# Will this change to a Trainium2 kernel pass its check?

The kernel runs 3 model parts in a row (bertb, ebf, cerebras) on the 8 cores of one Trainium2 chip. It is written with Tile and Bass and kept as a source tree under src/, which a build step joins into one file. The check builds it, runs it in the instruction-level simulator with the race detector on, and compares the outputs with a reference. The source before the change passes.

## The change

~~~diff
--- a/src/bertb/attend.py
+++ b/src/bertb/attend.py
@@ -31,15 +31,15 @@
     nc.vector.wait_ge(att["mx"], 3 * g + 3)
     if g >= 8:
         nc.vector.wait_ge(att["rw"], g - 7)
-    softmax.neg_max(nc, k.t["nm"][0:m, g % 8 : g % 8 + 1], k.t["pm"][0:m, 3 * g % 12 : 3 * g % 12 + 3], att["nm"])
+    softmax.neg_max(nc, k.t["nm"][0:m, g % 8, 64:65], k.t["pm"][0:m, 3 * g % 12 : 3 * g % 12 + 3], att["nm"])
 def turn(k, c, u):
     nc, att = k.nc, k.s.att
     m, g = units(c)[u][1], unit0(c) + u
     nc.tensor.wait_ge(att["nm"], g + 1)
     if u == 0 and c >= 2:
         nc.tensor.wait_ge(att["mv"], c - 1)
-    row = k.arena.bank(mix_bank(c), 1, m, 128 * u, row0=64)
-    nc.tensor.matmul(row, k.t["nm"][0:m, g % 8 : g % 8 + 1], k.t["ident"][0:m, 0:m], start=True, stop=True).then_inc(att["rw"], 1)
+    rows = k.arena.bank(mix_bank(c), 128, m, 128 * u)
+    nc.tensor.matmul(rows, k.t["nm"][0:m, g % 8], k.t["ident"][0:m, 0:m], start=True, stop=True).then_inc(att["rw"], 1)
 def row_copy(k, c):
     head, q0, nq = CHUNKS[c]
     k.nc.scalar.wait_ge(k.s.att["rw"], unit0(c + 1))
--- a/src/bertb/attend_order.py
+++ b/src/bertb/attend_order.py
@@ -29,6 +29,7 @@
     nc.vector.wait_ge(s.pe, n.pe)
     for edge in (slice(0, 4), slice(T - SEG0 + 4, T - SEG0 + 12)):
         nc.vector.memset(k.t["mixa"][:, edge], 0.0)
+    y.wait(nc.vector, project.columns(k, y))
     for j, piece in enumerate(PIECES[:EARLY]):
         run(k, (attend.score, *piece))
         if j % 2:
--- a/src/bertb/ffn.py
+++ b/src/bertb/ffn.py
@@ -111,10 +111,12 @@
             op = accumulate(k.nc, halves(k, i, DOWN[i])[b], [(t["hidT"][:, h, COLS[i]], part)], start=False, stop=h == 23)
         if h == 23 or (i == 0 and h % 6 == 5):
             y.up("pe", op)
-    def run(self, late_pads):
+    def run(self, late_pads, following):
         k, y, self.late_pads = self.k, self.y, late_pads
         for step, i, h in FLOW[3:]:
-            if step in ("project", "turn"):
+            if step == "next":
+                following()
+            elif step in ("project", "turn"):
                 getattr(self, step)(i)
             else:
                 getattr(self, step)(i, h)
--- a/src/bertb/plan.py
+++ b/src/bertb/plan.py
@@ -20,7 +20,6 @@
         ("own", [120, 2, D], BF16, 67136),
         ("gm_bm", [120, 2, D], BF16, 70208),
         ("pm", [128, 12], F32, 73280),
-        ("nm", [128, 16], BF16, 73344),
         ("bkq", [128, 3], F32, 73376),
         ("y0a", [128, 384], BF16, 73568),
         ("y0b", [120, D], BF16, 75104),
@@ -30,6 +29,7 @@
         ("mixa", [64, PAD - SEG0 + 4], BF16, 4096),
         ("send", [128, 8, LOC], BF16, 6688),
         ("rinv", [64, 512], F32, 9632),
+        ("nm", [128, 8, 128], BF16, 11712),
     ]
     ffn = [
         ("zhat1", [120, D], BF16, 13824),
@@ -43,6 +43,7 @@
     return hid | A.table(arena, A.WORK, A.END, first + over_xs + ffn)
 PROJECT_AT = 20
 TURN_AT, UP_AT = 16, 20
+NEXT_AT = 18
 BESIDE = 12
 def flow():
     out = [("vec", 1, 0), ("project", 1, 0), ("turn", 1, 0)]
@@ -54,12 +55,12 @@
         if x >= UP_AT:
             out += up0[(x - UP_AT) * BESIDE // (48 - UP_AT) : (x - UP_AT + 1) * BESIDE // (48 - UP_AT)]
     for h in range(24):
-        out += up0[BESIDE + h : BESIDE + h + 1] + [("down", 0, h)]
+        out += [("next", 0, 0)] * (h == NEXT_AT) + up0[BESIDE + h : BESIDE + h + 1] + [("down", 0, h)]
     return out
 def raises(step, tile, h):
     if step == "down":
         return int(h % 24 == 23 if tile else h % 6 == 5)
-    return {"vec": 3, "project": 1 + tile, "turn": 2, "up": 1}[step]
+    return {"vec": 3, "project": 1 + tile, "turn": 2, "next": 2, "up": 1}[step]
 PE_PROJECT, PE_ATTEND, PE_VEC = 1, 18, 21
 FLOW, AFTER = flow(), {}
 PE_END = PE_VEC
--- a/src/bertb/project.py
+++ b/src/bertb/project.py
@@ -29,11 +29,13 @@
         tile(k, y, tiles, i)
     heads = {"row": select(k, y, k.t["rows0"][0:1, B_KQV : B_KQV + 576].rearrange("p (i c) -> p i c", i=3), ("row", 48))}
     heads["k"] = select(k, y, k.t["wkqv"][:, 0], ("wk", 32))
+    warm(k, 6, 4)
     columns = biases(k, y, heads["row"])
     heads["q"] = select(k, y, k.t["wkqv"][:, 1], ("wq", 32))
     for engine in (k.nc.scalar, k.nc.vector):
         y.wait(engine, columns)
     chunk(k, y, tiles, 0, 0, heads["k"])
+    warm(k, 6, 3)
     chunk(k, y, tiles, 0, 1, heads["q"])
     for i in range(4, 10):
         tile(k, y, tiles, i)
@@ -126,6 +128,9 @@
     nc.gpsimd.tensor_tensor(halves[0], halves[0], halves[1], ALU.add).then_inc(s.pool, 1)
     nc.gpsimd.memset(k.t["send"][64:128], 0.0).then_inc(s.pool, 1)
     return n._replace(pool=n.pool + 7)
+def columns(k, y):
+    k.nc.vector.wait_ge(k.s.pe, PE_ATTEND)
+    return y.up("dve", k.nc.vector.memset(k.t["nm"][:], 0.0))
 def windows(tensor, first, width):
     rows, cols = tensor.shape
     return bass.AP(tensor, first, [[cols, rows], [32, 24], [1, width]])
--- a/src/ebf/attend.py
+++ b/src/ebf/attend.py
@@ -61,24 +61,26 @@
     def taps(self, g):
         self.done["taps", g] = conv.taps(self.k, self.y, g, 7, self.done["bank7"])
     def project(self, g):
-        self.done["project"] = conv.project(self.k, self.y, g, 7, self.done["bank7"])
+        self.done["project", g] = conv.project(self.k, self.y, g, 7, self.done["bank7"])
     def local(self, g):
-        if g in (0, 1, 2):
+        if g < 3:
             self.done["bank7"] = conv.gate(self.k, self.y, g, 7, self.done["taps", g])
-        elif g == 3:
-            self.done["bank7"] = conv.local(self.k, self.y, 0, 7, self.done["project"])
-    def begin(self, queries, bank4):
-        self.bank4 = bank4
+        elif g < 5:
+            self.done["bank7"] = conv.local(self.k, self.y, g - 3, 7, self.done["project", g - 3])
+    def begin(self, queries, bank4, gained):
+        self.bank4, self.done["bank7"] = bank4, gained
         self.y.wait(self.k.nc.tensor, queries)
         self.score(0)
+        self.taps(0)
         tables.load(self.k, tables.LOG_EXP)
         self.bias(0)
         self.bias(1)
         self.exponential(0)
     def run(self, gained):
         k, y, t = self.k, self.y, self.k.t
-        self.done["bank7"] = gained
-        steps = iter(ATTEND[1:])
+        self.local(0)
+        y.wait(k.nc.tensor, gained)
+        steps = iter(ATTEND[2:])
         for p in range(HEADS // 2 + 1):
             if 0 < p < HEADS // 2:
                 self.bias(2 * p)
@@ -91,7 +93,8 @@
             elif p:
                 self.copy(2 * p - 2)
                 self.copy(2 * p - 1)
-            self.local(p - 1)
+            if p:
+                self.local(p)
             if p < HEADS // 2:
                 self.exponential(2 * p + 1)
             for step, i in steps:
--- a/src/ebf/gate.py
+++ b/src/ebf/gate.py
@@ -72,10 +72,10 @@
         else:
             y.up("act", nc.scalar.activation(out=out, in_=src, func=ACT.Identity, bias=bias[c], scale=gain[c]))
     return y.at("dve"), y.at("pool"), y.at("act")
-def edges(k, y, gained):
-    t = k.t
+def edges(k, y, gained, chunks):
+    u, par = k.t["uT"][:, chunks], k.t["par"]
     y.wait(k.nc.vector, *gained)
     for side, edge in ((2, slice(0, 4)), (3, slice(LOC - 4, LOC))):
-        y.up("dve", k.nc.vector.tensor_scalar(t["uT"][:, :, edge], t["uT"][:, :, edge], t["par"][:, side : side + 1], None, ALU.mult))
+        y.up("dve", k.nc.vector.tensor_scalar(u[:, :, edge], u[:, :, edge], par[:, side : side + 1], None, ALU.mult))
     return y.at("dve")
 
--- a/src/ebf/hand.py
+++ b/src/ebf/hand.py
@@ -8,7 +8,6 @@
     nc.gpsimd.wait_ge(s.tx, 64)
     nc.gpsimd.wait_ge(s.dve, n.dve)
     nc.gpsimd.wait_ge(s.act, n.act)
-    exchange.gather(k, k.dram["y1_all"][:, :], x, "seg2", "R p f -> S (R p) f")
     norm.stats(nc, s, n.dve, halves(x), t["stat"], m, 0, EPS, t["par"], [(s.dve, n.dve), (s.act, n.act)])
     norm.apply(nc, s, n.dve + 4, n.pool + 1, t["xhat3"][:], x, t["stat"], m, 0)
     return n._replace(dve=n.dve + 5, pool=n.pool + 1)
@@ -26,5 +25,6 @@
     nc.gpsimd.wait_ge(s.dve, n.dve + 1)
     to, mine = t["hand_all"][:].rearrange("p r c q -> p r (c q)"), t["hand_own"][:].rearrange("p c q -> p (c q)")
     exchange.gather(k, to, mine, "hand", "R p f -> S p R f")
+    exchange.gather(k, k.dram["y1_all"][:, :], t["y1"][0:m, :], "seg2", "R p f -> S (R p) f")
     return n._replace(dve=n.dve + 1, pe=n.pe + 1)
 
--- a/src/ebf/merge.py
+++ b/src/ebf/merge.py
@@ -2,7 +2,7 @@
 from src.common.mm import accumulate, cols, pair
 from src.common.types import ACT, ALU
 from src.common.vec import column
-from src.ebf import conv, taps
+from src.ebf import taps
 from src.ebf.config import LOC, MID, OWN, near
 from src.ebf.plan import B_MERGE
 def project(k, y):
@@ -21,7 +21,6 @@
     taps.merge(k, y, 8, 12)
     y.wait(nc.scalar, turned[1])
     copied.append(y.up("act", nc.scalar.copy(flat(1), k.arena.bank16(1, 128, 3 * LOC))))
-    conv.local(k, y, 1, 5, conv.project(k, y, 1, 5, copied[0]))
     stream.arrived(nc.tensor, k.s, w)
     y.wait(nc.tensor, *copied)
     done = []
--- a/src/ebf/plan.py
+++ b/src/ebf/plan.py
@@ -5,20 +5,19 @@
 from src.common.types import BF16, F32
 from src.ebf.config import D, LOC, MID, OWN
 def attend_flow():
-    out = [("score", 0)]
+    out, local = [("score", 0), ("taps", 0)], [("taps", 1), ("taps", 2), ("project", 0), ("project", 1)]
     for p in range(6):
         out += [("product", 2 * p - 2)] * (p > 0) + [("turn", 2 * p)] + [("score", p + 1)] * (p < 5)
-        out += [(("taps", p), ("project", 0))[p == 3]] * (p < 4) + [("product", 2 * p - 1)] * (p > 0) + [("turn", 2 * p + 1)]
+        out += local[p : p + 1] + [("product", 2 * p - 1)] * (p > 0) + [("turn", 2 * p + 1)]
     return out + [("product", 10), ("product", 11)]
-PE_NORM = before.PE_END
-PE_KEYS = PE_NORM + 2
+PE_KEYS = before.PE_END
 PE_GATE = PE_KEYS + 8
 PE_QUERIES = PE_GATE + 27
 PE_ATTEND = PE_QUERIES + 6
 ATTEND = attend_flow()
 AFTER = {step: PE_ATTEND + i + 1 for i, step in enumerate(ATTEND)}
 PE_PROJECT = PE_ATTEND + len(ATTEND)
-PE_MERGE = PE_PROJECT + 9
+PE_MERGE = PE_PROJECT + 8
 PE_NORM_M = PE_MERGE + 5
 PE_UP = PE_NORM_M + 3
 PE_DOWN = PE_UP + 12
@@ -88,7 +87,7 @@
         bias(1),
     ]
     for b in range(2):
-        out.append(Unit(f"ebf_out{b}", [128, 6, D], by_chunks(rows("out", D * b, D * b + D), 3), PE_PROJECT + 3))
+        out.append(Unit(f"ebf_out{b}", [128, 6, D], by_chunks(rows("out", D * b, D * b + D), 3), AFTER["project", 1]))
     out.append(Unit("ebf_o", [128, 6, D], by_chunks(w("o", 0, D), 3), PE_MERGE))
     for b in range(2):
         out.append(Unit(f"ebf_merge{b}", [128, 6, D], by_chunks(rows("merge", D * b, D * b + D), 3), PE_NORM_M))
--- a/src/schedule.py
+++ b/src/schedule.py
@@ -37,8 +37,7 @@
             pid = consts.index(k)
             k.u.update(stream.place(arena, bertb_plan.units(ins) + ebf_plan.units(ins, dram["pbpad"], pid) + cer_plan.units(ins, pid)))
             first += [u.tensor[:] for u in k.u.values()]
-            n = bertb(k, pid)
-            n = ebf(k, n, pid)
+            n = ebf(k, *bertb(k, pid), pid)
         store(nc, tc, pid, [(outs[0][:, :], dram["y0"][:, :])])
         last = [x[:] for name, x in late.items() if name != "y2_all0"] + [t[name][:] for name in cer_plan.FROM_BEFORE]
         last += [u.tensor[:] for u in k.u.values() if u.name.startswith("cerebras")] + [arena.psum[:], dram["y1_all"][:]]
@@ -81,9 +80,12 @@
     stream.load(nc, s, units[2:upto])
     nc.sync.wait_ge(s.keys, exchange.ARRIVED)
     stream.load(nc, s, units[upto:])
-    flow.run(x1_pads)
-    n = norms.norm_m1(k, y.n, [bertb_plan.AFTER["down", 1, x] for x in (23, 47)])
-    return taps.select(k, n)
+    marks = []
+    def following():
+        y.n = taps.select(k, norms.norm_m1(k, y.n, [bertb_plan.AFTER["down", 1, x] for x in (23, 47)]))
+        marks.extend(norm_in.emit(k, y))
+    flow.run(x1_pads, following)
+    return y, marks
 def early_loads(k, pid):
     early = [u for u in k.u.values() if not u.after]
     step = lambda lo, hi: stream.load(k.nc, k.s, early[lo:hi])
@@ -98,10 +100,8 @@
     cer_load.columns(k, pid)
     load.own_last(k, pid)
     step(8, 11)
-def ebf(k, n, pid):
-    y = Tally(k, n)
-    h_a, h_g = norm_in.emit(k, y)
-    keys, values = ebf_project.keys_values(k, y, h_a)
+def ebf(k, y, normed, pid):
+    keys, values = ebf_project.keys_values(k, y, normed[0])
     ready = y.n.dve
     ebf_project.send(k, y, keys, values)
     n = y.n
@@ -117,9 +117,9 @@
     queries = y.at("act")
     gained = gate.gains(k, y, scaled)
     attention = ebf_attend.Attention(k, y, rows)
-    attention.begin(queries, scaled)
+    attention.begin(queries, scaled, gate.edges(k, y, gained[:1], slice(0, 7)))
     taps.late_pads(k, y, gained)
-    attention.run(gate.edges(k, y, gained))
+    attention.run(gate.edges(k, y, gained, slice(7, 12)))
     exchange.grant(k, "hand_free", dve=y.n.dve)
     output.send(k, y.n)
     y.n = cer_load.zero(k, y.n)
~~~

## Review

The change moves nm to a padded [128, 8, 128] tile, and moves the normalisation into the flow. Where do nm, rinv and the over_xs tiles lie in the arena, and what else covers bytes 11712 to 13760?

~~~text
$ cat -n src/bertb/plan.py | sed -n '1,80p'
1	from concourse import bass
2	from src.bertb.config import D, HALF, LOC, SEG0, T, WIDE
3	from src.common import arena as A
4	from src.common.stream import Unit, by_chunks
5	from src.common.types import BF16, F32
6	PAD = T + 8
7	def tensors(arena):
8	    first = [
9	        ("xs", [128, 10, D], BF16, 0),
10	        ("xT", [128, 6, PAD], BF16, 15360),
11	        ("wkqv", [128, 3, 6, 192], BF16, 30816),
12	        ("ka", [128, T], BF16, 42336),
13	        ("kb", [128, T], BF16, 44896),
14	        ("qa", [128, T], BF16, 47456),
15	        ("qbn", [64, PAD], BF16, 50016),
16	        ("qb", [128, 8 * HALF], BF16, 52608),
17	        ("vab", [128, 10, 2, 128], BF16, 54080),
18	        ("recv", [128, 8, WIDE], BF16, 59200),
19	        ("rows0", [128, 2112], BF16, 62272),
20	        ("own", [120, 2, D], BF16, 67136),
21	        ("gm_bm", [120, 2, D], BF16, 70208),
22	        ("pm", [128, 12], F32, 73280),
23	        ("nm", [128, 16], BF16, 73344),
24	        ("bkq", [128, 3], F32, 73376),
25	        ("y0a", [128, 384], BF16, 73568),
26	        ("y0b", [120, D], BF16, 75104),
27	    ]
28	    over_xs = [
29	        ("pt", [128, 4, 512], BF16, 0),
30	        ("mixa", [64, PAD - SEG0 + 4], BF16, 4096),
31	        ("send", [128, 8, LOC], BF16, 6688),
32	        ("rinv", [64, 512], F32, 9632),
33	    ]
34	    ffn = [
35	        ("zhat1", [120, D], BF16, 13824),
36	        ("gm_bm0", [128, 2, 384], BF16, 33856),
37	        ("x1T", [128, 6, WIDE], BF16, 55616),
38	        ("tmp1", [120, D], F32, 57920),
39	        ("tmp0", [128, 384], F32, 62752),
40	        ("zhat0", [128, 384], BF16, 67136),
41	    ]
42	    hid = A.table(arena, A.DIAG, A.WORK, [("hidT", [128, 24, WIDE], BF16, 21504)])
43	    return hid | A.table(arena, A.WORK, A.END, first + over_xs + ffn)
44	PROJECT_AT = 20
45	TURN_AT, UP_AT = 16, 20
46	BESIDE = 12
47	def flow():
48	    out = [("vec", 1, 0), ("project", 1, 0), ("turn", 1, 0)]
49	    up0 = [("up", 0, h) for h in range(24)]
50	    for h in range(24):
51	        out += [("project", 0, 0)] * (h == PROJECT_AT) + [("up", 1, h)]
52	    for x in range(48):
53	        out += [("turn", 0, 0)] * (x == TURN_AT) + [("down", 1, x)]
54	        if x >= UP_AT:
55	            out += up0[(x - UP_AT) * BESIDE // (48 - UP_AT) : (x - UP_AT + 1) * BESIDE // (48 - UP_AT)]
56	    for h in range(24):
57	        out += up0[BESIDE + h : BESIDE + h + 1] + [("down", 0, h)]
58	    return out
59	def raises(step, tile, h):
60	    if step == "down":
61	        return int(h % 24 == 23 if tile else h % 6 == 5)
62	    return {"vec": 3, "project": 1 + tile, "turn": 2, "up": 1}[step]
63	PE_PROJECT, PE_ATTEND, PE_VEC = 1, 18, 21
64	FLOW, AFTER = flow(), {}
65	PE_END = PE_VEC
66	for item in FLOW:
67	    PE_END += raises(*item)
68	    AFTER[item] = PE_END
69	ATT = {"sc": 48, "mx": 48, "nm": 16, "rw": 16, "rc": 5, "st": 50, "ex": 50, "av": 50, "mv": 5}
70	B_KQV, B_O, B_DOWN = 0, 576, 1344
71	def units(ins):
72	    wo, up, down = ins["bertb_w_o"], ins["bertb_w_up"], ins["bertb_w_down"]
73	    lo, hi = slice(0, 64), slice(64, 128)
74	    out = []
75	    for h in range(2):
76	        a = bass.AP(wo, 128 * h * D, [[D, 64], [192 * D, 4], [1, D]])
77	        b = bass.AP(wo, 64 * D, [[D, 64], [192 * D, 4], [1, D]])
78	        out.append(Unit(f"bertb_wo{h}", [128, 4, D], [(lo, a), (hi, b)], AFTER["project", 0, 0]))
79	    for b in range(4):
80	        src = up[:, 768 * b : 768 * b + 768].rearrange("(k p) n -> p k n", p=128)
~~~

The listing of plan.py has nm at 73344 before the change; the diff places it at bytes 11712 to 13760 inside xs (0 to 15360), past rinv's end at 11680 and before zhat1 at 13824; the memset is before the first score pieces. Which reads of xs in project.py come before PE_ATTEND?

~~~text
$ cat -n src/bertb/project.py | sed -n '1,80p'
1	from concourse import bass
2	from src.bertb.config import HALF, HEAD, SEG0, T
3	from src.bertb.plan import B_KQV, PE_ATTEND
4	from src.common import tables
5	from src.common.mm import accumulate, warm
6	from src.common.tally import Tally
7	from src.common.types import ACT, ALU, U32
8	CHUNKS = ((0, 512), (512, 512), (1024, 256))
9	ON_ACT = (1, 3, 5, 7)
10	def frames(k, n):
11	    nc, s, t = k.nc, k.s, k.t
12	    nc.gpsimd.wait_ge(s.pool, n.pool)
13	    for name in ("qa", "ka", "kb", "qb"):
14	        nc.gpsimd.memset(t[name][64:128, :], 0.0).then_inc(s.pool, 1)
15	    nc.gpsimd.wait_ge(s.pool, n.pool + 4)
16	    for head in range(2):
17	        nc.gpsimd.memset(t["vab"][:, :, head, HEAD:], 1.0).then_inc(s.pool, 1)
18	    nc.gpsimd.wait_ge(s.pool, n.pool + 6)
19	    for name in ("ka", "kb"):
20	        nc.gpsimd.memset(t[name][64:65, :], 1.0).then_inc(s.pool, 1)
21	    return n._replace(pool=n.pool + 8)
22	def emit(k, n):
23	    y = Tally(k, n)
24	    tables.load(k, tables.LOG_EXP)
25	    k.nc.tensor.wait_ge(k.s.pool, 4)
26	    warm(k, 6, 5)
27	    tiles = {}
28	    for i in range(4):
29	        tile(k, y, tiles, i)
30	    heads = {"row": select(k, y, k.t["rows0"][0:1, B_KQV : B_KQV + 576].rearrange("p (i c) -> p i c", i=3), ("row", 48))}
31	    heads["k"] = select(k, y, k.t["wkqv"][:, 0], ("wk", 32))
32	    columns = biases(k, y, heads["row"])
33	    heads["q"] = select(k, y, k.t["wkqv"][:, 1], ("wq", 32))
34	    for engine in (k.nc.scalar, k.nc.vector):
35	        y.wait(engine, columns)
36	    chunk(k, y, tiles, 0, 0, heads["k"])
37	    chunk(k, y, tiles, 0, 1, heads["q"])
38	    for i in range(4, 10):
39	        tile(k, y, tiles, i)
40	    chunk(k, y, tiles, 1, 0)
41	    select(k, y, k.t["wkqv"][:, 2], ("wv", 32))
42	    chunk(k, y, tiles, 1, 1)
43	    chunk(k, y, tiles, 2, 0)
44	    chunk(k, y, tiles, 2, 1)
45	    assert y.n.pe == PE_ATTEND
46	    return y.n
47	def select(k, y, w, arrived):
48	    rows, i, _ = w.shape
49	    k.nc.vector.wait_ge(k.s.first[arrived[0]], arrived[1])
50	    mask = k.t["par"][0:rows, 0:1].bitcast(U32).unsqueeze(1).broadcast_to([rows, i, 64])
51	    y.wait(k.nc.vector, y.at("dve"))
52	    return y.up("dve", k.nc.vector.copy_predicated(w[:, :, 0:64], mask, w[:, :, 128:192]))
53	def biases(k, y, row):
54	    nc, t = k.nc, k.t
55	    y.wait(nc.tensor, row)
56	    for j in range(2):
57	        op = nc.tensor.matmul(
58	            k.arena.bank(7, 128, 1, j), t["rows0"][:, B_KQV + 192 * j : B_KQV + 192 * j + 128], t["ones"][:, 0:1], start=True, stop=True
59	        )
60	    y.wait(nc.vector, y.up("pe", op))
61	    y.up("dve", nc.vector.tensor_copy(t["bkq"][:, 0:2], k.arena.bank(7, 128, 2)))
62	    return y.up("dve", nc.vector.tensor_scalar(t["bkq"][:, 2:3], k.arena.bank(7, 128, 1, 1), 0.125, None, ALU.mult))
63	def tile(k, y, tiles, i):
64	    nc, t = k.nc, k.t
65	    bank = i % 4
66	    nc.tensor.wait_ge(k.s.first[f"x{i // 2}"], 16)
67	    if i >= 4:
68	        y.wait(nc.tensor, tiles[i - 4])
69	    for c in range(6):
70	        op = nc.tensor.transpose(k.arena.bank16(bank, 128, 128, 128 * c), t["xs"][:, i, 128 * c : 128 * c + 128], t["ident"][:])
71	    there = y.up("pe", op)
72	    src = k.arena.bank16(bank, 128, 768).rearrange("p (c q) -> p c q", c=6)
73	    dst = t["xT"][:, :, 128 * i : 128 * i + 128]
74	    if i in ON_ACT:
75	        y.wait(nc.scalar, there)
76	        tiles[i] = y.up("act", nc.scalar.copy(dst, src))
77	    else:
78	        y.wait(nc.vector, there)
79	        tiles[i] = y.up("dve", nc.vector.tensor_copy(dst, src))
80	def chunk(k, y, tiles, c, j, weights=None):
~~~

How does src/bertb/ffn.py emit its steps, and which PSUM banks do they use around down step 18 of tile 0, where the next step is inserted?

~~~text
$ cat -n src/bertb/ffn.py | sed -n '1,80p'
1	from src.bertb import norms
2	from src.bertb.config import LOC, WIDE
3	from src.bertb.plan import AFTER, ATT, B_DOWN, B_O, FLOW, PE_END
4	from src.common import hidden, stream, vec
5	from src.common.mm import accumulate, cols, pair
6	from src.common.types import ACT
7	from src.common.vec import column
8	from src.ebf import taps
9	COLS = (slice(0, 64), slice(64, WIDE))
10	TOKENS = (slice(0, 64), slice(64, LOC))
11	PROJECT, UP, DOWN = (1, 0), ((3, 5, 0, 2), (3, 4, 5, 0)), (4, 6)
12	EARLY = 6
13	def halves(k, i, bank):
14	    if i:
15	        return [pair(k.arena, bank, 128)[:, b] for b in range(2)]
16	    return [k.arena.bank(bank, 64, 384, row0=64 * b) for b in range(2)]
17	def pads(k, y):
18	    y.wait(k.nc.gpsimd, y.at("pool"))
19	    for name in ("recv", "hidT"):
20	        y.up("pool", k.nc.gpsimd.memset(k.t[name][:, :, LOC:], 0.0))
21	def late_pads(k, y):
22	    y.wait(k.nc.gpsimd, (k.s.pe, AFTER["turn", 1, 0]))
23	    return [y.up("pool", k.nc.gpsimd.memset(ap, 0.0)) for ap in (k.t["x1T"][:, :, LOC:], k.t["rows1"][:])]
24	class Flow:
25	    def __init__(self, k, y, pads):
26	        self.k, self.y, self.pads, self.free, self.there, self.bias = k, y, pads, {}, {}, cols(k.t["vec"], column("bertb_b_up"), 24)
27	    def beside(self):
28	        k, y = self.k, self.y
29	        out = {35: [self.vec], 37: [lambda: self.residual(1)], 42: [lambda: self.project(1)]}
30	        for c in range(EARLY):
31	            out.setdefault(36 + c, []).append(lambda c=c: taps.gate(k, y, c, c + 1))
32	        return out
33	    def vec(self):
34	        k, y = self.k, self.y
35	        k.nc.tensor.wait_ge(k.s.att["mx"], ATT["mx"])
36	        y.n = vec.transpose(k.nc, k.s, y.n, k.arena, k.t["vec_rows"], k.t["ident"], k.t["vec"], 2)
37	        self.free[2] = y.at("dve")
38	        taps.query_bias(k, y)
39	    def residual(self, i):
40	        k, t = self.k, self.k.t
41	        k.nc.tensor.wait_ge(k.s.first["own"], 64)
42	        k.nc.tensor.wait_ge(k.s.first["rows0"], 32)
43	        rows, m = ((64, 64), (120, 128))[i]
44	        for b, ps in enumerate(halves(k, i, PROJECT[i])):
45	            accumulate(k.nc, ps, [(t["ident"][0:rows, 0:m], t["own"][0:rows, i, 384 * b : 384 * b + 384])], stop=False)
46	        for b, ps in enumerate(halves(k, i, PROJECT[i])):
47	            accumulate(k.nc, ps, [(t["ones"][:, 0:m], t["rows0"][:, B_O + 384 * b : B_O + 384 * b + 384])], start=False, stop=False)
48	    def project(self, i):
49	        k, y, t = self.k, self.y, self.k.t
50	        wo = [k.u[f"bertb_wo{h}"] for h in range(2)]
51	        if i:
52	            for w in wo:
53	                stream.arrived(k.nc.tensor, k.s, w)
54	            y.wait(k.nc.tensor, self.pads)
55	        else:
56	            self.residual(0)
57	        for sem in (("mix0b", "mix0c"), ("mix0a",))[i]:
58	            k.nc.tensor.wait_ge(k.s.rx[sem], 16)
59	        marks, ps = [], halves(k, i, PROJECT[i])
60	        for r, b in [(r, b) for b in range(2) for r in range(8)] if i else [(r, b) for r in range(8) for b in range(2)]:
61	            w = wo[r % 2].tensor[:, r // 2, 384 * b : 384 * b + 384]
62	            op = accumulate(k.nc, ps[b], [(t["recv"][:, r, COLS[i]], w)], start=False, stop=r == 7)
63	            if r == 7 and (i or b):
64	                marks.append(y.up("pe", op))
65	        self.there["normed", i] = norms.norm_a1(k, y, marks) if i else norms.norm_a0(k, y)
66	    def turn(self, i):
67	        k, y = self.k, self.y
68	        self.there["x1T", i] = (norms.turn0, norms.turn1)[i](k, y, self.there["normed", i])
69	        self.free[2] = self.there["x1T", i][0]
70	        if i:
71	            self.free |= dict.fromkeys((3, 4, 5), (k.s.att["ex"], ATT["ex"]))
72	            self.free[0] = self.there["normed", 1][1]
73	    def up(self, i, h):
74	        k, y, t = self.k, self.y, self.k.t
75	        w = k.u[f"bertb_up{h // 6}"]
76	        if h == 0:
77	            y.wait(k.nc.tensor, *self.there["x1T", i])
78	        if i and h % 6 == 0:
79	            stream.arrived(k.nc.tensor, k.s, w)
80	        bank = UP[i][h % 4]
~~~

Which lines of ffn.py follow line 80, including the down step and the run method that the change edits?

~~~text
$ cat -n src/bertb/ffn.py | sed -n '81,150p'
81	        ps = k.arena.bank(bank, 128, (64, 120)[i])
82	        weights = lambda c: w.tensor[:, c, 128 * (h % 6) : 128 * (h % 6) + 128]
83	        pairs = [(weights(c), t["x1T"][:, c, TOKENS[i]]) for c in range(6)]
84	        hidden.chunk(k, ps, pairs, self.free[bank], y.n.pe + 1, t["hidT"][:, h, TOKENS[i]], ACT.Gelu_apprx_tanh, self.bias[h])
85	        y.add(pe=1, act=1)
86	        self.free[bank] = self.there["hid", i, h] = y.at("act")
87	    def down_bias(self, i):
88	        k, t = self.k, self.k.t
89	        m = (64, 128)[i]
90	        if i:
91	            k.nc.tensor.wait_ge(k.s.att["mv"], ATT["mv"])
92	            self.y.wait(k.nc.tensor, self.late_pads)
93	        else:
94	            self.y.wait(k.nc.tensor, self.free[DOWN[0]])
95	        for b, ps in enumerate(halves(k, i, DOWN[i])):
96	            accumulate(k.nc, ps, [(t["ones"][:, 0:m], t["rows0"][:, B_DOWN + 384 * b : B_DOWN + 384 * b + 384])], stop=False)
97	        for c in range(3):
98	            for b, ps in enumerate(halves(k, i, DOWN[i])):
99	                accumulate(k.nc, ps[:, 128 * c : 128 * c + 128], [(t["x1T"][:, 3 * b + c, COLS[i]], t["ident"][:])], start=False, stop=False)
100	    def down(self, i, h):
101	        k, y, t = self.k, self.y, self.k.t
102	        if h == 0:
103	            self.down_bias(i)
104	        each, h = ([h // 24] if i else [0, 1]), h % 24
105	        w = k.u[f"bertb_down{h // 6}"]
106	        if each == [0] and h % 6 == 0:
107	            stream.arrived(k.nc.tensor, k.s, w)
108	        y.wait(k.nc.tensor, self.there["hid", i, h])
109	        for b in each:
110	            part = w.tensor[:, h % 6, 384 * b : 384 * b + 384]
111	            op = accumulate(k.nc, halves(k, i, DOWN[i])[b], [(t["hidT"][:, h, COLS[i]], part)], start=False, stop=h == 23)
112	        if h == 23 or (i == 0 and h % 6 == 5):
113	            y.up("pe", op)
114	    def run(self, late_pads):
115	        k, y, self.late_pads = self.k, self.y, late_pads
116	        for step, i, h in FLOW[3:]:
117	            if step in ("project", "turn"):
118	                getattr(self, step)(i)
119	            else:
120	                getattr(self, step)(i, h)
121	            if (step, i, h) == ("up", 1, 12):
122	                taps.gate(k, y, EARLY, 12)
123	        assert y.n.pe == PE_END
~~~

The nm memset waits for tensor count 18 (PE_ATTEND), which covers the printed xs transposes; ffn.py showed up and down banks: UP[0] is 3, 5, 0, 2, DOWN[0] is 4, DOWN[1] is the pair at 6. The hazards are nm bytes shared with later tiles, and the banks and counts of the inserted next step. Which banks and counts does norm_in.py use?

~~~text
$ cat -n src/ebf/norm_in.py | sed -n '1,60p'
1	from src.common import norm, transpose
2	from src.common.mm import cols, halves
3	from src.common.vec import column
4	from src.ebf.config import EPS, LOC
5	def emit(k, y):
6	    nc, s, t = k.nc, k.s, k.t
7	    x = t["y0b"][:]
8	    y.wait(nc.vector, y.at("dve"))
9	    norm.stats(nc, s, y.n.dve, halves(x), t["stat"], LOC, 16, EPS, t["par"])
10	    norm.apply(nc, s, y.n.dve + 4, y.n.pool + 1, t["xhat"][:], x, t["stat"], LOC, 16)
11	    y.add(dve=5, pool=1)
12	    y.wait(nc.tensor, y.at("dve"))
13	    transpose.to_psum(nc, s, k.arena, t["xhat"], t["ident"], LOC, (0, 1))
14	    y.add(pe=2)
15	    nc.vector.wait_ge(s.pe, y.n.pe - 1)
16	    nc.scalar.wait_ge(s.pe, y.n.pe)
17	    marks = []
18	    for out, g, b in (("haT", "ebf_g_a", "ebf_b_a"), ("hgT", "ebf_g_g", "ebf_b_g")):
19	        outs = [t[out][:, c, :] for c in range(6)]
20	        gain, bias = cols(t["vec"], column(g), 6), cols(t["vec"], column(b), 6)
21	        transpose.out_dve(nc, s, k.arena, outs, gain, bias, LOC, 0)
22	        transpose.out_act(nc, s, k.arena, outs, gain, bias, LOC, 1)
23	        y.add(dve=3, act=3)
24	        marks.append((y.at("dve"), y.at("act")))
25	    return marks
~~~

The norm_in.py lines place the transposes in banks 0 and 1, and ffn.py puts up(0,22) in bank 0 while the tensor engine waits for hid 22 just in down(0,22), after the new step at 18. Do norm_m1 in norms.py and its waits give an order with the scalar engine?

~~~text
$ cat -n src/bertb/norms.py | sed -n '74,125p'
74	def norm_m1(k, n, pe):
75	    nc, s, t = k.nc, k.s, k.t
76	    ps = pair(k.arena, 6, 120)
77	    nc.vector.wait_ge(s.first["bcast"], 32)
78	    norm.stats(nc, s, n.dve, ps, t["stat"], 120, 16, EPS, k.t["par"], [(s.pe, x) for x in pe])
79	    nc.vector.wait_ge(s.dve, n.dve + 4)
80	    scale(k, n._replace(dve=n.dve + 4, pool=n.pool + 1), halves(t["tmp1"][:]), ps, halves(t["gm_bm"][:, 0, :]), t["stat"][0:120, 16:32])
81	    nc.vector.scalar_tensor_tensor(
82	        t["y0b"][:], t["tmp1"][:], t["stat"][0:120, 16 + norm.RSTD : 17 + norm.RSTD], t["gm_bm"][:, 1, :], ALU.mult, ALU.add
83	    ).then_inc(s.dve, 1)
84	    return n._replace(dve=n.dve + 6, pool=n.pool + 1)
85	def norm_m0(k, n, pe):
86	    nc, s, t = k.nc, k.s, k.t
87	    ps = k.arena.bank(4, 128, 384)
88	    nc.vector.wait_ge(s.first["bcast0"], 64)
89	    nc.vector.wait_ge(s.pe, pe)
90	    stats0(k, n, ps, False)
91	    nc.vector.wait_ge(s.dve, n.dve + 5)
92	    scale(k, n._replace(dve=n.dve + 5, pool=n.pool + 1), t["tmp0"][:], ps, t["gm_bm0"][:, 0, :], t["stat"][:, 0:16])
93	    rstd = t["stat"][:, norm.RSTD : norm.RSTD + 1]
94	    nc.vector.scalar_tensor_tensor(t["y0a"][:], t["tmp0"][:], rstd, t["gm_bm0"][:, 1, :], ALU.mult, ALU.add).then_inc(s.dve, 1)
95	    return n._replace(dve=n.dve + 7, pool=n.pool + 1)
96	def scale(k, n, tmp, ps, gain, stat):
97	    nc, s = k.nc, k.s
98	    nc.vector.scalar_tensor_tensor(tmp, ps, stat[:, norm.MEAN : norm.MEAN + 1], gain, ALU.subtract, ALU.mult).then_inc(s.dve, 1)
99	    nc.vector.wait_ge(s.dve, n.dve + 1)
100	    nc.vector.wait_ge(s.pool, n.pool)
~~~

Which lines in src/common define the transpose helpers, with their waits and engines?

~~~text
$ grep -rnE . src/common/transpose.py
1:from src.common.types import ACT, ALU
2:def to_psum(nc, s, arena, x, ident, m, banks):
3:    for k in range(6):
4:        op = nc.tensor.transpose(arena.bank16(banks[k // 3], 128, m, m * (k % 3)), x[0:m, 128 * k : 128 * k + 128], ident[0:m, 0:m])
5:        if k % 3 == 2:
6:            op.then_inc(s.pe, 1)
7:def out_dve(nc, s, arena, outs, gain, bias, m, bank):
8:    for k in range(3):
9:        nc.vector.tensor_scalar(outs[k], arena.bank16(bank, 128, m, m * k), gain[k], bias[k], ALU.mult, ALU.add).then_inc(s.dve, 1)
10:def out_act(nc, s, arena, outs, gain, bias, m, bank):
11:    for k in range(3, 6):
12:        nc.scalar.activation(out=outs[k], in_=arena.bank16(bank, 128, m, m * (k - 3)), func=ACT.Identity, bias=bias[k], scale=gain[k]).then_inc(s.act, 1)
~~~

Which engine runs stats, rstd, apply and normalize in the norm helper, and do these wait for any scalar-engine count before the transposes?

~~~text
$ cat -n src/common/norm.py | sed -n '1,80p'
1	from src.common.types import ACT, ALU
2	MEAN, VAR, RSTD, SHIFT = 12, 13, 14, 15
3	REGION = 16
4	def stats(nc, s, dve, x, stat, m, base, eps, par, there=()):
5	    st = stat[0:m, base : base + 12].rearrange("p (a b) -> p a b", a=2)
6	    for i in range(2):
7	        if there:
8	            nc.vector.wait_ge(*there[i])
9	        nc.vector.bn_stats(out=st[:, i, :], in_=x[:, i, :]).then_inc(s.dve, 1)
10	    nc.vector.wait_ge(s.dve, dve + 2)
11	    nc.vector.bn_aggr(out=stat[0:m, base + MEAN : base + VAR + 1], in_=st).then_inc(s.dve, 1)
12	    rstd(nc, s, dve + 3, stat, m, base, eps, par)
13	def rstd(nc, s, dve, stat, m, base, eps, par):
14	    col = lambda c: stat[0:m, base + c : base + c + 1]
15	    nc.vector.wait_ge(s.dve, dve)
16	    nc.vector.tensor_scalar(col(VAR), col(VAR), eps, None, ALU.add).then_inc(s.dve, 1)
17	    nc.gpsimd.wait_ge(s.dve, dve + 1)
18	    nc.gpsimd.tensor_tensor(col(RSTD), col(VAR), par[0:m, 4:5], ALU.pow).then_inc(s.pool, 1)
19	def shift_op(nc, s, pool, stat, m, base):
20	    col = lambda c: stat[0:m, base + c : base + c + 1]
21	    nc.gpsimd.wait_ge(s.pool, pool)
22	    nc.gpsimd.tensor_scalar(col(SHIFT), col(MEAN), col(RSTD), -1.0, ALU.mult, ALU.mult).then_inc(s.pool, 1)
23	def apply(nc, s, dve, pool, out, x, stat, m, base):
24	    col = lambda c: stat[0:m, base + c : base + c + 1]
25	    nc.vector.wait_ge(s.dve, dve)
26	    nc.vector.wait_ge(s.pool, pool)
27	    nc.vector.tensor_scalar(out, x, col(MEAN), col(RSTD), ALU.subtract, ALU.mult).then_inc(s.dve, 1)
28	def normalize(nc, s, out, x, stat, m, base):
29	    col = lambda c: stat[0:m, base + c : base + c + 1]
30	    nc.scalar.activation(out=out, in_=x, func=ACT.Identity, bias=col(SHIFT), scale=col(RSTD)).then_inc(s.act, 1)
~~~

How does hidden.chunk place its waits: on which engine does the gelu read the bank, and what does the tensor engine wait for?

~~~text
$ grep -rnE . src/common/hidden.py
1:from src.common.mm import accumulate
2:def chunk(k, ps, pairs, free, pe, out, func, bias):
3:    nc, s = k.nc, k.s
4:    accumulate(nc, ps, pairs, after=free).then_inc(s.pe, 1)
5:    nc.scalar.wait_ge(s.pe, pe)
6:    nc.scalar.activation(out=out, in_=ps, func=func, bias=bias).then_inc(s.act, 1)
~~~

The hidden lines show the scalar engine reads each up bank after a pe count; norm helpers printed no wait on act before the transposes. The mark of hid 22 is awaited in down(0,22), past the new step. How does Tally.wait behave?

~~~text
$ grep -rnE . src/common/tally.py
1:class Tally:
2:    def __init__(self, k, n):
3:        self.s, self.n = k.s, n
4:    def at(self, name):
5:        return getattr(self.s, name), getattr(self.n, name)
6:    def add(self, **counts):
7:        self.n = self.n._replace(**{name: getattr(self.n, name) + count for name, count in counts.items()})
8:    def up(self, name, op):
9:        op.then_inc(getattr(self.s, name), 1)
10:        self.add(**{name: 1})
11:        return self.at(name)
12:    def wait(self, engine, *marks):
13:        last = {}
14:        for sem, count in marks:
15:            if count > last.get(id(sem), (sem, -1))[1]:
16:                last[id(sem)] = sem, count
17:        for sem, count in last.values():
18:            engine.wait_ge(sem, count)
~~~

Tally.wait adds no hidden wait, so nothing printed orders the gelu of up(0,22) with the bank 0 transposes. Where does lib describe the race detector?

~~~text
$ grep -rnE '([Rr]ace.?(detect|condition|check)|happens.before|vector.?clock)' lib/concourse
(library or docs, not printed)
~~~

The lib grep pointed to race_detector.pyi line 2. Does its description say that an unordered pair is reported?

~~~text
$ cat -n lib/concourse/race_detector.pyi | sed -n '1,80p'
(library or docs, not printed)
~~~

The detector stub has a class PsumBankConflict, which covers two engines that use the same PSUM bank in the same quadrant of 32 partitions without an order between them, even if one only reads or their bytes differ. Does the check report the unordered bank 0 access at the inserted step?

## Verdict

1. The next step now stands before down(0,18). It calls norm_m1, select and norm_in.emit, whose transposes write banks 0 and 1 (norm_in.py line 13).
2. UP[0] is (3, 5, 0, 2), so up(0,22) uses bank 0. It is emitted beside down(0,10), and the scalar engine reads the bank in its gelu (hidden.py line 6).
3. Before the change, down(0,22) and down(0,23) waited for hid 22 and 23 on the tensor engine, ahead of the transposes. Now the tensor engine has waited for hid 17 (down) and hid 19 (bank reuse by up(0,23)).
4. norm_in.py line 12 waits for the vector count. That chain (norm_m1, stats, apply) waits for down(1,47), pool and vector counts, and no printed line of it waits for the gelu of hid 22. The transposes can overwrite or collide in bank 0: this weighs most and should fire as a race.
5. nm: bytes 11712 to 13760 clear rinv (11680) and zhat1 (13824); the printed transposes of xs end before pe 18, and the memset waits for it. The 128-row matmul gives zero outside row 64, and mv guards bank reuse.
6. Open: the delayed seg2 gather, the ebf counts and the bank 7 chain; unit reuse of ebf_out was not followed. They weigh less.

Forecast: data race.

## The check

~~~text
tile_stack_bertb_ebf_cerebras.py: 49 modules, 2320 lines
E   concourse.bass_interp.WorkerRaceCondition: Worker process crashed during simulation: 1 (exit code 1), 2 (exit code 1), 3 (exit code 1), 4 (exit code 1), 5 (exit code 1), 6 (exit code 1), 7 (exit code 1), 8 (exit code 1)
E   Worker 1 raised bass_rust.PsumBankConflict: PSUM bank conflict (core 0): PE WRITE(psum) and the earlier Activation READ(psum) both use PSUM bank 0, partitions 0-31, and nothing orders them: the earlier instruction is Activation instruction #135 and engine PE is only synchronized with Activation instructions through #132. Two engines may not access one 2048-byte PSUM bank within the same 32-partition quadrant at the same time, reads included and whether or not their bytes overlap (here partitions 0-127 on Activation and 0-127 on PE): the bank is one single-ported RAM per partition and the hardware does not arbitrate. On trn2 the NEFF runs to completion and NRT reports TRAINIUM_NC_ERROR_TYPE_PSUM_COLLISION (NRT_EXEC_COMPLETED_WITH_ERR, code 1004), a colliding read can return corrupted data and a colliding Activation or DVE write is mostly dropped; measured for every pairing of a PE write, an Activation read or write and a DVE read or write in one block, clean across quadrants and across banks. Order the two with a semaphore wait, or put them on different banks. (neuron-cc's schedul
E   Prior Instruction I-1967 : ACT Activation wait:S[pe]>=81 out=[dt.bfloat16@timed_kernel/hidT_104_set+4224:[[4608, 128], [1, 64]]] in=[dt.float32@psum_set:[[4096, 128], [1, 64]], dt.float32@timed_kernel/vec_97_set+22:[[384, 128], [1, 1]], 1, 0] func=ActivationFunctionType.Gelu_apprx_tanh  update:S[act]++1 layer=timed_kernel
E   Current Instruction I-2035 :  PE Matmult wait:S[dve]>=74 out=[dt.bfloat16@psum_set:[[8192, 128], [1, 120]]] in=[dt.bfloat16@timed_kernel/ident_94_set:[[128, 120], [1, 120]], dt.bfloat16@timed_kernel/xhat_153_set:[[768, 120], [1, 128]]] start_tensor_calc=True stop_tensor_calc=True is_transpose=True tile_size=(128, 128) tile_position=(0, 0)  layer=timed_kernel
E   Prior READ AP: PhysicalAccessPattern(ap=[[4096, 128], [1, 64]], offset=0, dtype=dt.float32, dynamic_ap_info=None, memref='psum', memsetref='psum_set', shape_register=None, bass_ap=None)
E   Current WRITE AP: PhysicalAccessPattern(ap=[[8192, 128], [1, 120]], offset=0, dtype=dt.bfloat16, dynamic_ap_info=None, memref='psum', memsetref='psum_set', shape_register=None, bass_ap=None)
E   Prior Instruction Traceback:
E     File "test_sim_stack_bertb_ebf_cerebras.py", line 1161, in test_tile_stack_bertb_ebf_cerebras
E       _rtest()
E     File "test_sim_stack_bertb_ebf_cerebras.py", line 867, in test_tile_stack_bertb_ebf_cerebras
E       _ret = tile_stack_bertb_ebf_cerebras_kernel(tc, ins, outs)
E     File "src/main.py:15, in tile_stack_bertb_ebf_cerebras_kernel
E       schedule__run(tc, ins, outs)
E     File "src/schedule.py:40, in schedule__run
E       n = schedule__ebf(k, *schedule__bertb(k, pid), pid)
E     File "src/schedule.py:87, in schedule__bertb
E       flow.run(x1_pads, following)
E     File "src/bertb/ffn.py:122, in run
E       getattr(self, step)(i, h)
E     File "src/bertb/ffn.py:84, in up
E       common_hidden__chunk(k, ps, pairs, self.free[bank], y.n.pe + 1, t["hidT"][:, h, bertb_ffn__TOKENS[i]], common_types__ACT.Gelu_apprx_tanh, self.bias[h])
E     File "src/common/hidden.py:6, in common_hidden__chunk
E       nc.scalar.activation(out=out, in_=ps, func=func, bias=bias).then_inc(s.act, 1)
E   Current Instruction Traceback:
E     File "test_sim_stack_bertb_ebf_cerebras.py", line 1161, in test_tile_stack_bertb_ebf_cerebras
E       _rtest()
E     File "test_sim_stack_bertb_ebf_cerebras.py", line 867, in test_tile_stack_bertb_ebf_cerebras
E       _ret = tile_stack_bertb_ebf_cerebras_kernel(tc, ins, outs)
E     File "src/main.py:15, in tile_stack_bertb_ebf_cerebras_kernel
E       schedule__run(tc, ins, outs)
E     File "src/schedule.py:40, in schedule__run
E       n = schedule__ebf(k, *schedule__bertb(k, pid), pid)
E     File "src/schedule.py:87, in schedule__bertb
E       flow.run(x1_pads, following)
E     File "src/bertb/ffn.py:118, in run
E       following()
E     File "src/schedule.py:86, in following
E       marks.extend(ebf_norm_in__emit(k, y))
E     File "src/ebf/norm_in.py:13, in ebf_norm_in__emit
E       common_transpose__to_psum(nc, s, k.arena, t["xhat"], t["ident"], ebf_config__LOC, (0, 1))
E     File "src/common/transpose.py:4, in common_transpose__to_psum
E       op = nc.tensor.transpose(arena.bank16(banks[k // 3], 128, m, m * (k % 3)), x[0:m, 128 * k : 128 * k + 128], ident[0:m, 0:m])
E   (The other workers' errors are in this exception's `raised`, and on stderr.)
1 failed
~~~

## Finding the cause

The answer is yes: the check reports the bank 0 conflict between the transpose and the gelu of an up step. Does a tensor wait for that gelu before norm_in.emit make the check pass?

PsumBankConflict on PSUM bank 0: a tensor engine transpose from norm_in.py line 13 writes it (transpose.py line 4) with no order after the gelu read of hidden.py line 6, scalar instruction 135, while the tensor engine is synchronized through 132. up(0,22) uses UP[0][2] = bank 0 and is the last such reader. Its mark was awaited by down(0,22) on the tensor engine, and norm_in.emit came after flow.run. The change sets NEXT_AT = 18 in plan.py and calls norm_in.emit from following() in schedule.py, before down(0,22). The waits ahead reach hid 19 through up(0,23), and the vector wait of norm_in.py line 12 carries no later scalar count. The mark is held in flow.free[0] when following() is called: up(0,22), emitted beside down(0,10), puts it there, and up(0,23) uses bank 2.

~~~diff
--- a/src/schedule.py
+++ b/src/schedule.py
@@ -83,6 +83,7 @@
     marks = []
     def following():
         y.n = taps.select(k, norms.norm_m1(k, y.n, [bertb_plan.AFTER["down", 1, x] for x in (23, 47)]))
+        y.wait(nc.tensor, flow.free[0])
         marks.extend(norm_in.emit(k, y))
     flow.run(x1_pads, following)
     return y, marks
~~~

The bank 0 conflict should be gone, because the tensor engine waits for the gelu of up(0,22) before the transposes. The check likely passes; the moved seg2 gather and the ebf weight slots could still raise another error.

~~~text
tile_stack_bertb_ebf_cerebras.py: 49 modules, 2321 lines
Relative error of output 0 in the simulator: 3.541e-03
Relative error of output 1 in the simulator: 5.659e-03
Relative error of output 2 in the simulator: 6.470e-03
1 passed
~~~

## Why

With NEXT_AT = 18 in src/bertb/plan.py, following() in src/schedule.py calls norm_in.emit before down(0,18). Its transposes write PSUM bank 0, which the scalar engine reads in the gelu of up(0,22), emitted beside down(0,10). The tensor engine's own wait for that gelu stands in down(0,22), now behind the transposes. The check raised PsumBankConflict on bank 0: the read was scalar instruction 135, and the tensor engine was synchronized through 132. One tensor wait on flow.free[0] before norm_in.emit, with the rest of the change kept, made the check pass. In these runs the transposes into bank 0 held where the tensor engine had waited for the gelu of up(0,22) ahead of them, and failed where that wait came after them.

Read before the verdict: src/bertb/plan.py:1-80, src/bertb/project.py:1-80, src/bertb/ffn.py:1-80, src/bertb/ffn.py:81-150, src/ebf/norm_in.py:1-60, src/bertb/norms.py:74-125, src/common/norm.py:1-80, lib/concourse/race_detector.pyi:1-80.
